# Will this change to a Trainium2 kernel pass its check?

The kernel runs 3 model parts in a row (pythia1b, helium, granmoe) on the 8 cores of one Trainium2 chip. It is written with Tile and Bass and kept as a source tree under src/, which a build step joins into one file. The check builds it, runs it in the instruction-level simulator with the race detector on, and compares the outputs with a reference. The source before the change passes.

## The change

~~~diff
--- a/src/common/rows.py
+++ b/src/common/rows.py
@@ -10,12 +10,17 @@
     there = evacuate.copy(k, nc.vector, bank, done, out, src)
     s.frees(done, *(own[j] for j in which))
     s.frees(there, rows)
-def send(k, dst, src, cols=slice(0, 256)):
-    k.x.send_home(dst[:, :, :, :], lambda r: [(dst[:, t, r, cols], src[:, t, 0, cols]) for t in range(2)])
+def send(k, dst, src):
+    k.x.send_home(dst[:, :, :, :], lambda r: [(dst[:, t, r, :], src[:, t, 0, :]) for t in range(2)])
 def send_tiles(k, rows):
     k.x.send_home(rows[:], lambda r: [(rows[:, t, j, r], rows[:, t, j, 0]) for t in range(2) for j in range(2)])
 def store(k, engines, stores):
     for _ in k.x.at_home(*engines):
         for queue, rows, out in stores:
-            queue.dma_start(out=out.rearrange("(t p) n -> p t n", p=Q), in_=rows)
+            if len(rows.shape) == 3 and len(out.shape) == 2:
+                out = out.rearrange("(t p) n -> p t n", p=Q)
+            queue.dma_start(out=out, in_=rows)
+def halves(queues, tensors, out):
+    tiles = out.rearrange("(t p) (r j f) -> t p r j f", p=Q, j=2, f=P)
+    return [(queues[t], rows[:, t], tiles[t, :, :, j]) for j, rows in enumerate(tensors) for t in range(2)]
 
--- a/src/granmoe/norm.py
+++ b/src/granmoe/norm.py
@@ -1,26 +1,12 @@
 from src.common import rms, setup
 from src.common.names import ACT, ALU
-from src.common.order import wait
 from src.granmoe.config import EPS, K, ROWS
-from src.helium.config import LAST
 def rows(k, s):
-    nc, p, he = k.nc, k.gr, k.he
+    nc, p = k.nc, k.gr
     nc.scalar.preload_act_table(ACT.Sqrt)
-    bank = k.banks.next(s)
-    wait(nc.tensor, bank.free)
-    out = bank.f[:, 0:K * ROWS]
-    for r in range(8):
-        nc.tensor.matmul(out, lhsT=k.use(k.ident)[:], rhs=he.last_recv[:, r, :, :], start=r == 0, stop=False, skip_group_check=True)
-    for j in range(2):
-        inst = nc.tensor.matmul(out.rearrange("p (r j t) -> p r j t", r=4, j=2)[:, :, j, :], lhsT=k.ident[:], rhs=k.py.y[j][:, 0:4, LAST], start=False, stop=j == 1, skip_group_check=True)
-    done = k.pe.up(inst)
-    wait(nc.vector, done)
-    bank.free = there = k.dve.up(nc.vector.tensor_copy(out=p.y1[:], in_=out))
-    wait(nc.scalar, there)
     squared = k.act.up(nc.scalar.activation(out=p.sq[:], in_=p.y1[:], func=ACT.Square))
     gain = setup.columns(k, "granmoe_g_a", K).unsqueeze(2).to_broadcast([128, K, ROWS])
-    h = k.dve.up(nc.vector.tensor_tensor(out=p.h[:], in0=p.y1[:], in1=gain, op=ALU.mult), after=there)
-    s.frees(done, he.last_recv, *k.py.y)
+    h = k.dve.up(nc.vector.tensor_tensor(out=p.h[:], in0=p.y1[:], in1=gain, op=ALU.mult))
     s.frees(h, p.y1, p.h)
     s.frees(squared, p.y1)
     return h, squared
--- a/src/granmoe/plan.py
+++ b/src/granmoe/plan.py
@@ -13,7 +13,7 @@
         self.keys = [a("hm", 3072 * j, f"g_keys{j}", [P, 24, 64], BF, (8, 9)) for j in range(3)]
         self.v = [a("att", 5376 + 3072 * j, f"g_v{j}", [P, 24, 64], BF, (5, 10)) for j in range(3)]
         self.kt = a("early", 0, "g_kt", [P, PAIRS, KEYS], BF, (9, 10))
-        self.y1 = a("early", 14336, "g_y1", [P, K, ROWS], BF, (10, 11))
+        self.y1 = a("small", 0, "g_y1", [P, K, ROWS], BF, (0, 11))
         self.sq = a("early", 14720, "g_sq", [P, K, ROWS], BF, (10, 10))
         self.h = a("early", 15104, "g_h", [P, K, ROWS], BF, (10, 10))
         self.root = a("early", 15488, "g_root", [P, ROWS], F32, (10, 10))
--- a/src/helium/down.py
+++ b/src/helium/down.py
@@ -1,17 +1,14 @@
-from src.common import evacuate, matmul
+from src.common import matmul
 from src.common.names import ALU, P
 from src.common.order import wait
-from src.helium.config import FF, LAST, ROWS
+from src.helium.config import FF, ROWS
 def tile(k, s, d):
     nc, p = k.nc, k.he
     bank = k.banks.next(s)
     pairs = [(p.w_down[f // 2][0:n, f % 2, d * P:(d + 1) * P], p.hid[f][0:n]) for f, n in enumerate(FF)]
-    done = ready = matmul.group(k, bank, bank.f[:, 0:ROWS], pairs)
-    if d < 8:
-        ready = evacuate.copy(k, nc.scalar, bank, done, p.last[:, d, :], bank.f[:, LAST])
-        s.frees(ready, p.last)
+    done = matmul.group(k, bank, bank.f[:, 0:ROWS], pairs)
     row, part = k.py.y[d % 2], p.part[d // 8]
-    wait(nc.vector, ready)
+    wait(nc.vector, done)
     bank.free = k.dve.up(nc.vector.scalar_tensor_tensor(out=part[:, d % 8, :], in0=row[:, d // 2, :], scalar=0.125, in1=bank.f[:, 0:ROWS], op0=ALU.mult, op1=ALU.add))
     s.frees(bank.free, part, row)
     return done
--- a/src/helium/plan.py
+++ b/src/helium/plan.py
@@ -18,8 +18,6 @@
         self.hid = [a("hid", 384 * f, f"h_hid{f}", [P, ROWS], BF, (8, 9)) for f in range(len(FF))]
         self.part = [a("part", 6144 + 3072 * j, f"h_part{j}", [P, 8, ROWS], BF, (9, 10)) for j in range(2)]
         self.recv = [a("late", 3072 * j, f"h_recv{j}", [P, 8, ROWS], BF, (9, 11)) for j in range(2)]
-        self.last = a("small", 11520, "last_part", [P, 8, 24], BF, (9, 10))
-        self.last_recv = a("small", 0, "last_recv", [P, 8, 8, 24], BF, (0, 10))
         self.own = [a("small", 7680 + 384 * j, f"h_own{j}", [P, ROWS], BF, (10, 11)) for j in range(2)]
         self.rows = a("mlp", 8192, "h_rows", [96, 2, 2, 8, P], BF, (10, 11))
 
--- a/src/pythia1b/plan.py
+++ b/src/pythia1b/plan.py
@@ -36,6 +36,6 @@
         self.y = [a("late", 6144 + 3072 * j, f"y{j}", [P, 8, HALF], BF, (0, 10)) for j in range(2)]
         self.own = [[a("small", 6144 + 768 * (1 - h) + 384 * j, f"own{h}{j}", [P, HALF], BF, (5, 11)) for j in range(2)] for h in range(2)]
         self.acc = a("small", 9472, "acc", [P, HALF], F32, (6, 6))
-        self.rows = [a("mlp", 16384, "rows0", [Q, 2, 8, 256], BF, (10, 11)), a("small", 8448, "rows1", [Q, 2, 1, 256], BF, (6, 11))]
+        self.rows = [[a("mlp", 16384 + 4096 * j, f"rows0{j}", [Q, 2, 8, P], BF, (10, 11)) for j in range(2)], a("small", 8448, "rows1", [Q, 2, 1, 256], BF, (6, 11))]
         self.late_rows = k.nc.dram_tensor("late_rows", [Q, 2, 8, 256], BF)
 
--- a/src/schedule.py
+++ b/src/schedule.py
@@ -7,6 +7,7 @@
 from src.granmoe import rotation, scores as granmoe_scores
 from src.granmoe.plan import Plan as GranmoePlan
 from src.helium import down as helium_down, fold as helium_fold, gate, load as helium_load, norm as helium_norm
+from src.helium.config import LAST
 from src.helium.plan import Plan as HeliumPlan
 from src.pythia1b import down, fold, load, mix, norm, project, scores, tables, up
 from src.pythia1b.config import EARLY, LATE
@@ -16,7 +17,7 @@
     k = Kernel(tc, ins, outs)
     setup.place(k)
     k.py, k.he, k.gr = PythiaPlan(k), HeliumPlan(k), GranmoePlan(k)
-    targets = [*k.py.recv[LATE], *k.py.recv[EARLY], *k.py.y, k.he.last_recv, *k.he.recv, k.gr.recv, k.he.rows, k.py.rows[EARLY]]
+    targets = [*k.py.recv[LATE], *k.py.recv[EARLY], *k.py.y, k.gr.y1, *k.he.recv, k.gr.recv, k.he.rows, *k.py.rows[EARLY]]
     with tc.manual_schedule():
         k.nc.gpsimd.memset(k.gr.recv[:], 0.0)
         k.x = Exchange(k, [t[:] for t in targets] + [k.py.late_rows[:, :, :, :]], 17)
@@ -104,7 +105,6 @@
     with Section(k) as s:
         down.tiles(k, s, EARLY, EVEN[5:6])
         helium_down.tiles(k, s, range(8))
-    k.x.send(k.he.last_recv[:], k.he.last[:], repeat="R p d t -> S p R d t")
     k.x.scatter_parts(k.he.recv[0][:], k.he.part[0][:])
     with Section(k) as s:
         helium_down.tiles(k, s, range(8, 16))
@@ -113,50 +113,49 @@
 def granmoe(k):
     p, he = k.py, k.he
     with Section(k) as s:
-        down.tiles(k, s, EARLY, EVEN[6:])
+        down.tiles(k, s, EARLY, EVEN[6:7])
+        helium_fold.tile(k, s, 0)
+        down.tiles(k, s, EARLY, EVEN[7:])
+    k.x.send(k.gr.y1[:], he.own[0][:, LAST], repeat="R p t -> S p R t")
+    k.x.scatter_parts(p.recv[EARLY][0][:], p.part[EARLY][0][:])
     out = k.outs[0]
     rows.store(k, [ENG.SP], [(k.nc.sync, p.rows[LATE][:, :, 0], out[192:384, 0:256]),
                             (k.nc.sync, p.late_rows[:, :, 1:8].rearrange("p t r f -> p t (r f)"), out[192:384, 256:])])
     with Section(k) as s:
+        down.tiles(k, s, EARLY, ODD[:4])
+        h, squared = granmoe_norm.rows(k, s)
+        root = granmoe_norm.root(k, s, squared)
+        there = granmoe_project.emit(k, s, h, root)
+        down.tiles(k, s, EARLY, ODD[4:5])
+        new, _ = granmoe_project.turn(k, s, there)
+        down.tiles(k, s, EARLY, ODD[5:])
         helium_fold.arrived(k, s)
-    k.x.scatter_parts(p.recv[EARLY][0][:], p.part[EARLY][0][:])
+    k.x.scatter_parts(p.recv[EARLY][1][:], p.part[EARLY][1][:])
     with Section(k) as s:
         keys.pairs(k, s, range(12))
-        down.tiles(k, s, EARLY, ODD[:5])
-        folded = [helium_fold.tile(k, s, j) for j in range(2)]
-        h, squared = granmoe_norm.rows(k, s)
-        down.tiles(k, s, EARLY, ODD[5:6])
-        root = granmoe_norm.root(k, s, squared)
-        there = granmoe_project.emit(k, s, h, root)
-        rows.turn(k, s, he.own, (0, 1), he.rows, he.rows[:, :, :, 0], *folded)
-        down.tiles(k, s, EARLY, ODD[6:7])
+        there = granmoe_scores.emit(k, s)
+        folded = helium_fold.tile(k, s, 1)
+        rows.turn(k, s, he.own, (0, 1), he.rows, he.rows[:, :, :, 0], folded)
     rows.send_tiles(k, he.rows)
     with Section(k) as s:
-        new, _ = granmoe_project.turn(k, s, there)
-        down.tiles(k, s, EARLY, ODD[7:8])
-    k.x.scatter_parts(p.recv[EARLY][1][:], p.part[EARLY][1][:])
-    with Section(k) as s:
-        there = granmoe_scores.emit(k, s)
         folded = fold.tile(k, s, EARLY, 0)
-        warm.fill(k, s, 10)
         there = granmoe_mix.turn(k, s, there)
-        rows.turn(k, s, p.own[EARLY], (0,), p.rows[EARLY], p.rows[EARLY][:, :, 0, 0:128], folded)
-    rows.send(k, p.rows[EARLY], p.rows[EARLY], slice(0, 128))
+        rows.turn(k, s, p.own[EARLY], (0,), p.rows[EARLY][0], p.rows[EARLY][0][:, :, 0], folded)
+    rows.send(k, p.rows[EARLY][0], p.rows[EARLY][0])
     with Section(k) as s:
         there = granmoe_mix.values(k, s, there, new)
-        warm.fill(k, s, 5)
+        folded = fold.tile(k, s, EARLY, 1)
         output.project(k, s, there)
     output.send(k)
+    with Section(k) as s:
+        rows.turn(k, s, p.own[EARLY], (1,), p.rows[EARLY][1], p.rows[EARLY][1][:, :, 0], folded)
+    rows.send(k, p.rows[EARLY][1], p.rows[EARLY][1])
 def ends(k):
     p = k.py
     with Section(k) as s:
-        folded = fold.tile(k, s, EARLY, 1)
-        rows.turn(k, s, p.own[EARLY], (1,), p.rows[EARLY], p.rows[EARLY][:, :, 0, 128:256], folded)
-    rows.send(k, p.rows[EARLY], p.rows[EARLY], slice(128, 256))
-    with Section(k) as s:
-        warm.fill(k, s, 16)
+        warm.fill(k, s, 24)
         output.finish(k, s)
     k.nc.scalar.dma_start(out=k.outs[2][:, :], in_=k.gr.rows[:])
     rows.store(k, [ENG.SP], [(k.nc.sync, k.he.rows[:].rearrange("p t j r f -> p t (j r f)"), k.outs[1][:, :]),
-                            (k.nc.sync, p.rows[EARLY][:].rearrange("p t r f -> p t (r f)"), k.outs[0][0:192, :])])
+                            *rows.halves([k.nc.sync] * 2, p.rows[EARLY], k.outs[0][0:192, :])])
 
~~~

## Review

The change moves y1 of granmoe into region small at offset 0 as a receive target, drops last_recv, and reorders src/schedule.py. What does the schedule before the change import, and what does it order?

~~~text
$ cat -n src/schedule.py | sed -n '1,80p'
1	from src.common import rows, setup, warm
2	from src.common.exchange import Exchange
3	from src.common.kernel import Kernel
4	from src.common.names import ACT, ENG
5	from src.common.order import Section, wait
6	from src.granmoe import keys, load as granmoe_load, mix as granmoe_mix, norm as granmoe_norm, output, project as granmoe_project
7	from src.granmoe import rotation, scores as granmoe_scores
8	from src.granmoe.plan import Plan as GranmoePlan
9	from src.helium import down as helium_down, fold as helium_fold, gate, load as helium_load, norm as helium_norm
10	from src.helium.plan import Plan as HeliumPlan
11	from src.pythia1b import down, fold, load, mix, norm, project, scores, tables, up
12	from src.pythia1b.config import EARLY, LATE
13	from src.pythia1b.plan import Plan as PythiaPlan
14	EVEN, ODD = range(0, 16, 2), range(1, 16, 2)
15	def run(tc, ins, outs):
16	    k = Kernel(tc, ins, outs)
17	    setup.place(k)
18	    k.py, k.he, k.gr = PythiaPlan(k), HeliumPlan(k), GranmoePlan(k)
19	    targets = [*k.py.recv[LATE], *k.py.recv[EARLY], *k.py.y, k.he.last_recv, *k.he.recv, k.gr.recv, k.he.rows, k.py.rows[EARLY]]
20	    with tc.manual_schedule():
21	        k.nc.gpsimd.memset(k.gr.recv[:], 0.0)
22	        k.x = Exchange(k, [t[:] for t in targets] + [k.py.late_rows[:, :, :, :]], 17)
23	        first_rows(k)
24	        attention_and_late_rows(k)
25	        late_exchange(k)
26	        helium(k)
27	        granmoe(k)
28	        ends(k)
29	        k.x.close()
30	    k.arena.close()
31	def first_rows(k):
32	    weights = load.weights(k)
33	    setup.early(k)
34	    with Section(k) as s:
35	        load.rows(k, s)
36	        k.nc.scalar.preload_act_table(ACT.Sqrt)
37	        k.stream.batch(s, k.small[0], k.vectors[0].loads(), k.nc.scalar)
38	        k.stream.batch(s, k.small[1], k.vectors[1].loads(), k.nc.sync)
39	        k.stream.run(s, weights[:8])
40	        k.stream.batch(s, k.small[5], load.angles(k) + granmoe_load.angles(k), k.nc.sync)
41	        k.stream.run(s, weights[8:])
42	        norm.emit(k, s)
43	    load.residual(k)
44	    project.emit(k)
45	    rotation.emit(k)
46	def attention_and_late_rows(k):
47	    p = k.py
48	    with Section(k) as s:
49	        k.stream.run(s, helium_load.gate_up(k, 0))
50	        scores.emit(k, s)
51	        up.tiles(k, s, LATE, (0, 1, 2))
52	        mix.turn(k, s, LATE)
53	        up.tiles(k, s, LATE, (3,))
54	        mix.values(k, s, LATE)
55	        up.tiles(k, s, LATE, (4,))
56	        mix.turn(k, s, EARLY)
57	        up.tiles(k, s, LATE, (5,))
58	        mix.values(k, s, EARLY)
59	        up.tiles(k, s, LATE, (6, 7))
60	        s.frees(k.mark["scores"], p.q, p.k)
61	    with Section(k) as s:
62	        tables.residual(k, s)
63	    for j, which in enumerate((EVEN, ODD)):
64	        with Section(k) as s:
65	            down.tiles(k, s, LATE, which)
66	        k.x.scatter_parts(p.recv[LATE][j][:], p.part[LATE][j][:])
67	def late_exchange(k):
68	    p = k.py
69	    with Section(k) as s:
70	        up.tiles(k, s, EARLY, (0,))
71	        wait(k.nc.vector, k.mark["hid", EARLY, 0])
72	        fold.tile_on_dve(k, s, LATE, 0)
73	        up.tiles(k, s, EARLY, (1, 2, 3, 4))
74	    k.x.gather_tiles(p.y[0][:], p.own[LATE][0][:])
75	    with Section(k) as s:
76	        fold.tile(k, s, LATE, 1)
77	    k.x.gather_tiles(p.y[1][:], p.own[LATE][1][:])
78	    with Section(k) as s:
79	        up.tiles(k, s, EARLY, (5, 6))
80	        wait(k.nc.sync, k.mark["hid", EARLY, 6])
~~~

The schedule takes Exchange from src/common/exchange.py (line 2), and the diff feeds it with targets and sends. How do send, scatter_parts, send_home and at_home count semaphores and guard targets?

~~~text
$ cat -n src/common/exchange.py | sed -n '1,70p'
1	from concourse import bass
2	from concourse.replica_groups import get_cc_xor_peer_info
3	from src.common.names import CORES, ENG
4	ALL = [list(range(CORES))]
5	ARMS = 128
6	class Exchange:
7	    def __init__(self, k, targets, slots):
8	        self.k = k
9	        self.guard = k.tc.collective(replica_groups=ALL, shared_outs=targets, sems=slots)
10	        self.cc = self.guard.__enter__()
11	        self.slot = 0
12	    def close(self):
13	        self.guard.__exit__(None, None, None)
14	    def send(self, dst, src, **pattern):
15	        sem = self.cc.sems[self.slot]
16	        self.slot += 1
17	        inc = self.cc.remote_dma_broadcast_einops(dst, src, remote_sem=sem, **pattern)
18	        self.cc.wait_inc(sem, inc, acquire=[dst])
19	    def scatter_parts(self, dst, src):
20	        self.send(dst, src, rearrange="R p S t -> S p R t")
21	    def gather_tiles(self, dst, src):
22	        self.send(dst, src, repeat="R p t -> S p R t")
23	    def send_home(self, whole, pairs):
24	        sem = self.cc.sems[self.slot]
25	        self.slot += 1
26	        for arm in self.k.tc.SwitchCoreId([ENG.Pool], n=ARMS):
27	            rank = arm.logical % CORES
28	            if rank:
29	                peer = get_cc_xor_peer_info(arm.logical, rank)
30	                to = dict(rid=peer.peer_routing_id, pnc=peer.peer_pid, write_sem=sem.sem)
31	                pieces = [([bass.Src(src)], [bass.Dst(dst, **to)]) for dst, src in pairs(rank)]
32	                self.cc.remote_dma_fused([bass.RemoteDMATransfer(dma_engine_mask=peer.peer_dma_mask, pieces=pieces)])
33	            else:
34	                masks = (get_cc_xor_peer_info(arm.logical + r, r).peer_dma_mask for r in range(1, CORES))
35	                self.cc.wait_inc(sem, sum(mask.bit_count() for mask in masks), acquire=[whole])
36	    def at_home(self, *engines):
37	        for arm in self.k.tc.SwitchCoreId(engines, n=ARMS):
38	            if arm.logical % CORES == 0:
39	                yield
~~~

Exchange answered: lines 14-18 take one slot per send and wait through wait_inc with acquire of dst; send_home does so at line 35 for rank 0. How does src/common/order.py define wait, Count, Section and frees, and at what point does a freed tensor get released?

~~~text
$ cat -n src/common/order.py | sed -n '1,60p'
1	class Count:
2	    def __init__(self, tc, name):
3	        self.name, self.sem = name, tc.alloc_semaphore(name)
4	        self.n = 0
5	        self.entry = 0
6	        self.seen = {}
7	    def up(self, inst, after=None, by=1):
8	        if after is not None and after[1] > after[0].entry:
9	            inst.wait_op(after[0].sem, after[1] - after[0].entry, "sem-ge")
10	        inst.then_inc(self.sem, by)
11	        self.n += by
12	        return self, self.n
13	def wait(engine, *marks):
14	    for mark in marks:
15	        if mark is None:
16	            continue
17	        count, value = mark
18	        if value > count.entry and value > count.seen.get(engine, 0):
19	            engine.wait_ge(count.sem, value - count.entry)
20	            count.seen[engine] = value
21	class Section:
22	    def __init__(self, k):
23	        self.k, self.done, self.last, self.constants = k, {}, {}, {}
24	    def __enter__(self):
25	        for count in self.k.counts:
26	            count.entry = count.n
27	            count.seen = {}
28	        self.guard = self.k.tc.tile_critical(done=self.done)
29	        self.guard.__enter__()
30	        self.banks = {}
31	        self.k.section = self
32	        return self
33	    def frees(self, mark, *tensors):
34	        count, value = mark
35	        assert value > count.entry, "a mark from before this section"
36	        for t in tensors:
37	            before = self.last.get((t.name, count.name))
38	            self.last[t.name, count.name] = (count, max(value, before[1] if before else 0), t)
39	    def __exit__(self, *exc):
40	        if exc[0] is None:
41	            for bank in self.banks.values():
42	                if bank.free is not None and bank.free[1] > bank.free[0].entry:
43	                    self.frees(bank.free, bank.tensor)
44	            for count, value, t in self.last.values():
45	                self.done.setdefault((count.sem, value - count.entry), []).append(t[:])
46	            for count in self.k.counts:
47	                if count.n > count.entry:
48	                    self.done.setdefault((count.sem, count.n - count.entry), [])
49	            if self.done:
50	                self.done[next(iter(self.done))].extend(t[:] for t in self.constants.values())
51	            self.k.section = None
52	        return self.guard.__exit__(*exc)
~~~

The order code answered: a mark with value at or below count.entry is skipped (line 18), and Section exit hands tensors named in frees to tile_critical (lines 44-50). Hazards: scores.emit now shares a Section with keys.pairs, mix.turn leaves the Section of scores.emit, y1 loses its copy and wait. What does src/granmoe/scores.py wait for and free?

~~~text
$ cat -n src/granmoe/scores.py | sed -n '1,60p'
1	from src.common import matmul, softmax
2	from src.granmoe.config import KEYS, PAIRS
3	def emit(k, s, *marks):
4	    p = k.gr
5	    bank = k.banks.next(s)
6	    out = bank.f[0:48, 0:KEYS]
7	    done = matmul.group(k, bank, out, [(p.qb[:, 48 * i:48 * i + 48], p.kt[:, i, :]) for i in range(PAIRS)], *marks)
8	    there = softmax.rows(k, bank, done, out, p.p[:], p.soft)
9	    s.frees(done, p.qb, p.kt)
10	    s.frees(there, p.p, p.soft)
11	    return there
~~~

Which tensor does src/granmoe/keys.py write in pairs and pad, with which engine, and does it return or record a mark that a reader in the same Section could wait for?

~~~text
$ cat -n src/granmoe/keys.py | sed -n '1,60p'
1	from src.common import evacuate
2	from src.common.names import P
3	from src.common.order import wait
4	from src.granmoe.config import TILES
5	def pair(k, s, i):
6	    nc, p = k.nc, k.gr
7	    bank = k.banks.next(s)
8	    wait(nc.tensor, bank.free)
9	    for j, n in TILES:
10	        src = p.keys[j][:, 2 * i:2 * i + 2, :].rearrange("p b e -> p (b e)")
11	        inst = nc.tensor.matmul(bank.f[:, P * j:P * j + n], lhsT=src, rhs=k.use(k.ident)[:, 0:n], start=True, stop=True)
12	    done = k.pe.up(inst)
13	    there = evacuate.copy(k, nc.scalar if i % 2 else nc.vector, bank, done, p.kt[:, i, 0:320], bank.f[:, 0:320])
14	    s.frees(done, *p.keys)
15	    s.frees(there, p.kt)
16	def pad(k, s):
17	    t = k.gr.keys[2]
18	    s.frees(k.pool.up(k.nc.gpsimd.memset(t[64:128], 0.0)), t)
19	def pairs(k, s, which):
20	    for i in which:
21	        pair(k, s, i)
~~~

Scores lines 3-10 answered: emit hands its *marks on to matmul.group, the change passes none, and pair in keys.py returns no mark of its kt write. What do matmul.group, evacuate.copy and transpose.into in src/common wait for?

~~~text
$ grep -rnE 'def |wait\(|bank\.free|after=|return|\.up\(|next\(' src/common
src/common/evacuate.py:3:def copy(k, engine, bank, ready, out, in_):
src/common/evacuate.py:4:    wait(engine, ready)
src/common/evacuate.py:6:        bank.free = k.act.up(engine.copy(out=out, in_=in_))
src/common/evacuate.py:8:        bank.free = k.dve.up(engine.tensor_copy(out=out, in_=in_))
src/common/evacuate.py:9:    return bank.free
src/common/evacuate.py:10:def add_column(k, engine, bank, ready, out, in_, column):
src/common/evacuate.py:11:    wait(engine, ready)
src/common/evacuate.py:13:        bank.free = k.act.up(engine.activation(out=out, in_=in_, func=ACT.Identity, bias=column, scale=1.0))
src/common/evacuate.py:15:        bank.free = k.dve.up(engine.tensor_scalar_add(out, in_, column))
src/common/evacuate.py:16:    return bank.free
src/common/evacuate.py:17:def add_tensor(k, bank, ready, out, in_, other, column=None):
src/common/evacuate.py:19:    wait(nc.vector, ready)
src/common/evacuate.py:24:    bank.free = k.dve.up(inst)
src/common/evacuate.py:25:    return bank.free
src/common/evacuate.py:26:def add_then_scale(k, bank, ready, out, in_, column, factor):
src/common/evacuate.py:27:    wait(k.nc.vector, ready)
src/common/evacuate.py:28:    bank.free = k.dve.up(k.nc.vector.tensor_scalar(out=out, in0=in_, scalar1=column, scalar2=factor, op0=ALU.add, op1=ALU.mult))
src/common/evacuate.py:29:    return bank.free
src/common/transpose.py:2:def into(k, bank, pairs, rows, *marks):
src/common/transpose.py:4:    wait(nc.tensor, bank.free, *marks)
src/common/transpose.py:7:    return k.pe.up(inst)
src/common/warm.py:3:def fill(k, s, n):
src/common/warm.py:4:    bank = k.banks.next(s)
src/common/warm.py:6:    wait(k.nc.tensor, bank.free)
src/common/warm.py:9:    bank.free = k.pe.up(inst)
src/common/arena.py:16:    def __init__(self, nc):
src/common/arena.py:26:    def close(self):
src/common/arena.py:28:    def place(self, region, at, name, shape, dtype, phases):
src/common/arena.py:38:        return self.nc.alloc_sbuf_tensor_at(name, shape, dtype, offset=self.base + lo)
src/common/banks.py:3:    def __init__(self, nc, i):
src/common/banks.py:9:    def __init__(self, nc):
src/common/banks.py:12:    def next(self, section):
src/common/banks.py:16:        return bank
src/common/stream.py:4:    def __init__(self, k):
src/common/stream.py:9:    def load(self, s, tensor, dst, src, queue=None):
src/common/stream.py:13:        wait(queue, self.last[i])
src/common/stream.py:14:        self.last[i] = self.lanes[i].up(queue.dma_start(out=dst, in_=src), by=16)
src/common/stream.py:16:        return self.last[i]
src/common/stream.py:17:    def batch(self, s, count, loads, queue):
src/common/stream.py:19:            mark = count.up(queue.dma_start(out=dst, in_=src), by=16)
(117 lines in all)
~~~

How many banks does src/common/banks.py rotate, in what order does next hand them out, and which earlier pair would the bank of scores.emit have served?

~~~text
$ cat -n src/common/banks.py | sed -n '1,40p'
1	from src.common.names import BF, F32, P
2	class Bank:
3	    def __init__(self, nc, i):
4	        self.tensor = nc.alloc_psum_tensor(f"bank{i}", [P, 512], F32)
5	        self.f = self.tensor[:]
6	        self.b = self.tensor[:].bitcast(BF)
7	        self.free = None
8	class Banks:
9	    def __init__(self, nc):
10	        self.ring = [Bank(nc, i) for i in range(8)]
11	        self.turn = 0
12	    def next(self, section):
13	        bank = self.ring[self.turn % 8]
14	        self.turn += 1
15	        section.banks[bank.tensor.name] = bank
16	        return bank
~~~

Banks line 10 gives a ring of 8, so emit after 12 pairs takes the bank of pair 4. What do the docs pages say of the race detector and of dependencies inside a critical section?

~~~text
$ grep -rnE '[Rr]ace|uninit|critical' docs
(library or docs, not printed)
~~~

The docs grep pointed to Tile's Critical sections. Does src/common/matmul.py group add any wait besides bank.free and the marks that its caller passes?

~~~text
$ cat -n src/common/matmul.py | sed -n '1,20p'
1	from src.common.order import wait
2	def group(k, bank, out, pairs, *marks):
3	    nc = k.nc
4	    wait(nc.tensor, bank.free, *marks)
5	    last = len(pairs) - 1
6	    for i, (left, right) in enumerate(pairs):
7	        inst = nc.tensor.matmul(out, lhsT=left, rhs=right, start=i == 0, stop=i == last)
8	    return k.pe.up(inst)
~~~

matmul.py line 4 waits for bank.free and the passed marks and nothing else, so kt is uncovered for later pairs. Which lines of the Tile page describe Critical sections and their entry waits?

~~~text
$ grep -rnE 'tile_critical|Critical sections' docs/trainium-docs/programming-models/02-tile.md
(library or docs, not printed)
~~~

The grep pointed to lines 116-140 of 02-tile.md. By line 118 there, Tile does not order a section body's own instructions against each other. What does the text say of entry waits, of done, and of which engines wait for outside writers such as the arrival of y1?

~~~text
$ cat -n docs/trainium-docs/programming-models/02-tile.md | sed -n '116,176p'
(library or docs, not printed)
~~~

Line 118 of 02-tile.md and item 2 leave order inside a body to the kernel; with done=, line 153 makes earlier writers outside the body, such as y1's arrival, Tile's task. Which engine and count does src/common/evacuate.py copy use for a scalar and for a vector argument, so that the marks of even and odd pairs are certain?

~~~text
$ cat -n src/common/evacuate.py | sed -n '1,12p'
1	from src.common.names import ACT, ALU
2	from src.common.order import wait
3	def copy(k, engine, bank, ready, out, in_):
4	    wait(engine, ready)
5	    if engine is k.nc.scalar:
6	        bank.free = k.act.up(engine.copy(out=out, in_=in_))
7	    else:
8	        bank.free = k.dve.up(engine.tensor_copy(out=out, in_=in_))
9	    return bank.free
10	def add_column(k, engine, bank, ready, out, in_, column):
11	    wait(engine, ready)
12	    if engine is k.nc.scalar:
~~~

evacuate.py lines 5-9 count odd pairs on ACT and even pairs on DVE. Remaining question: does the check report the unordered reads of kt in scores.emit?

## Verdict

1. The change puts granmoe_scores.emit, without marks, into the Section of keys.pairs(range(12)). Before, it stood in a later Section, and Tile ordered kt, listed in done=, at the boundary (02-tile.md line 153).
2. Tile does not order one body's own instructions against each other (line 118). In keys.py, pair returns no mark of its kt write; scores.py line 7 waits for bank.free and passed marks (matmul.py line 4).
3. The ring has 8 banks (banks.py line 10). Pair i waits for pair i-8; emit, the 13th user, waits for pair 4 on DVE. The last ACT wait on PE is pair 3, from pair 11. PE therefore reads kt of pairs 5 to 11 while ACT (5, 7, 9, 11) and DVE (6, 8, 10) writes are unordered. This likely fires.
4. y1: its arrival is outside work that Tile orders (line 153, with done=). Small 0 was last_recv's.
5. mix.turn across Sections: scores.py line 10 frees p.p, so Tile orders it.
6. Slots: one send removed, one added. Cycles of waits were not excluded; a foreign or stale read of kt is possible, but the race weighs most.

Forecast: data race.

## The check

~~~text
tile_stack_pythia1b_helium_granmoe.py: 49 modules, 1369 lines
E   concourse.bass_interp.WorkerRaceCondition: Worker process crashed during simulation: 1 (exit code 1), 2 (exit code 1), 3 (exit code 1), 4 (exit code 1), 5 (exit code 1), 6 (exit code 1), 7 (exit code 1), 8 (exit code 1)
E   Worker 1 raised bass_rust.PsumBankConflict: PSUM bank conflict (core 0): PE WRITE(bank5) and the earlier DVE READ(bank5) both use PSUM bank 5, partitions 0-31, and nothing orders them: the earlier instruction is DVE instruction #186 and engine PE is only synchronized with DVE instructions through #184. Two engines may not access one 2048-byte PSUM bank within the same 32-partition quadrant at the same time, reads included and whether or not their bytes overlap (here partitions 0-63 on DVE and 0-127 on PE): the bank is one single-ported RAM per partition and the hardware does not arbitrate. On trn2 the NEFF runs to completion and NRT reports TRAINIUM_NC_ERROR_TYPE_PSUM_COLLISION (NRT_EXEC_COMPLETED_WITH_ERR, code 1004), a colliding read can return corrupted data and a colliding Activation or DVE write is mostly dropped; measured for every pairing of a PE write, an Activation read or write and a DVE read or write in one block, clean across quadrants and across banks. Order the two with a semaphore wait, or put them on different banks. (neuron-cc's scheduler fences such pairs, in a 
E   Prior Instruction I-2495 : DVE TensorCopy out=[dt.bfloat16@timed_kernel/g_kt_224_set+320:[[3852, 64], [321, 12]]] in=[dt.float32@bank5_set+48:[[512, 64], [2, 12]]]  update:S[dve]++1 layer=timed_kernel
E   Current Instruction I-2572 :  PE Matmult wait:S[act]>=72 out=[dt.float32@bank5_set:[[512, 128], [1, 128]]] in=[dt.bfloat16@timed_kernel/ident_94_set:[[128, 128], [1, 128]], dt.bfloat16@timed_kernel/g_keys0_218_set+384:[[1536, 128], [1, 128]]] start_tensor_calc=True stop_tensor_calc=True tile_size=(128, 128) tile_position=(0, 0)  layer=timed_kernel
E   Prior READ AP: PhysicalAccessPattern(ap=[[512, 64], [2, 12]], offset=48, dtype=dt.float32, dynamic_ap_info=None, memref='bank5', memsetref='bank5_set', shape_register=None, bass_ap=None)
E   Current WRITE AP: PhysicalAccessPattern(ap=[[512, 128], [1, 128]], offset=0, dtype=dt.float32, dynamic_ap_info=None, memref='bank5', memsetref='bank5_set', shape_register=None, bass_ap=None)
E   Prior Instruction Traceback:
E     File "test_sim_stack_pythia1b_helium_granmoe.py", line 1161, in test_tile_stack_pythia1b_helium_granmoe
E       _rtest()
E     File "test_sim_stack_pythia1b_helium_granmoe.py", line 867, in test_tile_stack_pythia1b_helium_granmoe
E       _ret = tile_stack_pythia1b_helium_granmoe_kernel(tc, ins, outs)
E     File "src/main.py:15, in tile_stack_pythia1b_helium_granmoe_kernel
E       schedule__run(tc, ins, outs)
E     File "src/schedule.py:28, in schedule__run
E       schedule__granmoe(k)
E     File "src/schedule.py:130, in schedule__granmoe
E       new, _ = granmoe_project__turn(k, s, there)
E     File "src/granmoe/project.py:38, in granmoe_project__turn
E       marks.append(count.up(copy(out=p.kt[r, :, 320], in_=src)))
E   Current Instruction Traceback:
E     File "test_sim_stack_pythia1b_helium_granmoe.py", line 1161, in test_tile_stack_pythia1b_helium_granmoe
E       _rtest()
E     File "test_sim_stack_pythia1b_helium_granmoe.py", line 867, in test_tile_stack_pythia1b_helium_granmoe
E       _ret = tile_stack_pythia1b_helium_granmoe_kernel(tc, ins, outs)
E     File "src/main.py:15, in tile_stack_pythia1b_helium_granmoe_kernel
E       schedule__run(tc, ins, outs)
E     File "src/schedule.py:28, in schedule__run
E       schedule__granmoe(k)
E     File "src/schedule.py:135, in schedule__granmoe
E       granmoe_keys__pairs(k, s, range(12))
E     File "src/granmoe/keys.py:21, in granmoe_keys__pairs
E       granmoe_keys__pair(k, s, i)
E     File "src/granmoe/keys.py:11, in granmoe_keys__pair
E       inst = nc.tensor.matmul(bank.f[:, common_names__P * j:common_names__P * j + n], lhsT=src, rhs=k.use(k.ident)[:, 0:n], start=True, stop=True)
E   (The other workers' errors are in this exception's `raised`, and on stderr.)
1 failed
~~~

## Finding the cause

The check named a PsumBankConflict on bank5 between the DVE copy at project.py line 38 and pair 3's PE write, not the kt race that was foreseen. Do the other workers in check.log report that same pair or another one, such as kt?

~~~text
$ grep -rnE 'Worker [0-9]+ raised|RaceCondition|PsumBankConflict|potentially conflicting|Current Instruction I-|Prior Instruction I-' check.log
461:E   concourse.bass_interp.WorkerRaceCondition: Worker process crashed during simulation: 1 (exit code 1), 2 (exit code 1), 3 (exit code 1), 4 (exit code 1), 5 (exit code 1), 6 (exit code 1), 7 (exit code 1), 8 (exit code 1)
462:E   Worker 1 raised bass_rust.PsumBankConflict: PSUM bank conflict (core 0): PE WRITE(bank5) and the earlier DVE READ(bank5) both use PSUM bank 5, partitions 0-31, and nothing orders them: the earlier instruction is DVE instruction #186 and engine PE is only synchronized with DVE instructions through #184. Two engi
464:E   Prior Instruction I-2495 : DVE TensorCopy out=[dt.bfloat16@timed_kernel/g_kt_224_set+320:[[3852, 64], [321, 12]]] in=[dt.float32@bank5_set+48:[[512, 64], [2, 12]]]  update:S[dve]++1 layer=timed_kernel
465:E   Current Instruction I-2572 :  PE Matmult wait:S[act]>=72 out=[dt.float32@bank5_set:[[512, 128], [1, 128]]] in=[dt.bfloat16@timed_kernel/ident_94_set:[[128, 128], [1, 128]], dt.bfloat16@timed_kernel/g_keys0_218_set+384:[[1536, 128], [1, 128]]] start_tensor_calc=True stop_tensor_calc=True tile_size=(128, 128) til
~~~

check.log answered: eight workers crashed, and the one report among the matched lines, worker 1's, sets DVE at project.py line 38 against PE at keys.py line 11; no race on kt is among them. Does src/granmoe/output.py hold another bank that two engines read while bank.free keeps one mark?

~~~text
$ cat -n src/granmoe/output.py | sed -n '1,50p'
1	from src.common import evacuate, fold, matmul, transpose
2	from src.common.names import ALU, P
3	from src.common.order import wait
4	from src.granmoe.config import K, RESIDUAL, ROWS
5	def zeros(k, s):
6	    nc, p = k.nc, k.gr
7	    k.mark["qb0"] = k.dve.up(nc.vector.memset(p.qb[:], 0.0))
8	    k.mark["mix0"] = k.dve.up(nc.vector.memset(p.mix[:], 0.0))
9	    s.frees(k.mark["qb0"], p.qb)
10	    s.frees(k.mark["mix0"], p.mix)
11	def project(k, s, there):
12	    nc, p = k.nc, k.gr
13	    bank = k.banks.next(s)
14	    for d in range(K):
15	        done = matmul.group(k, bank, bank.f[:, ROWS * d:ROWS * (d + 1)], [(p.w_o[:, g, P * d:P * (d + 1)], p.mix[:, g, :]) for g in range(2)], there)
16	    sent = evacuate.copy(k, nc.vector, bank, done, p.recv[:, 0], bank.f[:, 0:K * ROWS])
17	    s.frees(done, p.mix, p.w_o)
18	    s.frees(sent, p.recv)
19	def send(k):
20	    recv = k.gr.recv
21	    k.x.send_home(recv[:], lambda r: [(recv[:, r], recv[:, 0])])
22	def finish(k, s):
23	    nc, p = k.nc, k.gr
24	    bank = k.banks.next(s)
25	    done = fold.parts(k, bank, bank.f[:, 0:K * ROWS], [p.recv[:, r, :] for r in range(8)])
26	    wait(nc.vector, done)
27	    summed = bank.f[:, 0:K * ROWS].rearrange("p (c b) -> p c b", c=K)
28	    bank.free = there = k.dve.up(nc.vector.scalar_tensor_tensor(out=p.y2[:], in0=summed, scalar=RESIDUAL, in1=p.y1[:], op0=ALU.mult, op1=ALU.add))
29	    s.frees(done, p.recv)
30	    s.frees(there, p.y1, p.y2)
31	    for h, engine in enumerate((nc.scalar, nc.vector)):
32	        bank = k.banks.next(s)
33	        pairs = [(bank.b[0:ROWS, P * c:P * (c + 1)], p.y2[:, 4 * h + c, :]) for c in range(4)]
34	        turned = transpose.into(k, bank, pairs, P, there)
35	        s.frees(turned, p.y2)
36	        s.frees(evacuate.copy(k, engine, bank, turned, p.rows[:, 512 * h:512 * h + 512], bank.b[0:ROWS, 0:512]), p.rows)
~~~

Which banks and counts do the tile functions of src/pythia1b/down.py take, so that the three tiles of ODD[5:] between turn and pairs can be counted in the ring?

~~~text
$ cat -n src/pythia1b/down.py | sed -n '1,30p'
1	from src.common import evacuate, matmul
2	from src.common.names import P
3	from src.pythia1b.config import FF_TILES, HALF, HEAD_TILES
4	def tile(k, s, half, d, engine):
5	    nc, p = k.nc, k.py
6	    bank = k.banks.next(s)
7	    cols = slice(d * P, (d + 1) * P)
8	    pairs = [(p.w_o[:, m, cols], p.mix[half][:, m, :]) for m in range(HEAD_TILES)]
9	    pairs += [(p.w_down[f // 2][:, f % 2, cols], p.hid[half][f][:]) for f in range(FF_TILES)]
10	    done = matmul.group(k, bank, bank.f[:, 0:HALF], pairs)
11	    there = evacuate.copy(k, engine or (nc.scalar if d // 2 % 2 else nc.vector), bank, done, p.part[half][d % 2][:, d // 2, :], bank.f[:, 0:HALF])
12	    s.frees(there, p.part[half][d % 2])
13	    k.mark["down"] = there
14	    return done
15	def tiles(k, s, half, which, engine=None):
16	    p = k.py
17	    for d in which:
18	        done = tile(k, s, half, d, engine)
19	    s.frees(done, p.w_o, *p.w_down, p.mix[half], *p.hid[half])
~~~

Which lines of src/ set bank.free from a list of marks or hold bank tensors in frees, so that a second mark for one bank has a precedent?

~~~text
$ grep -rnE 'bank\.free = |bank\.tensor|vbank\.free|marks\[' src
src/common/evacuate.py:6:        bank.free = k.act.up(engine.copy(out=out, in_=in_))
src/common/evacuate.py:8:        bank.free = k.dve.up(engine.tensor_copy(out=out, in_=in_))
src/common/evacuate.py:13:        bank.free = k.act.up(engine.activation(out=out, in_=in_, func=ACT.Identity, bias=column, scale=1.0))
src/common/evacuate.py:15:        bank.free = k.dve.up(engine.tensor_scalar_add(out, in_, column))
src/common/evacuate.py:24:    bank.free = k.dve.up(inst)
src/common/evacuate.py:28:    bank.free = k.dve.up(k.nc.vector.tensor_scalar(out=out, in0=in_, scalar1=column, scalar2=factor, op0=ALU.add, op1=ALU.mult))
src/common/warm.py:9:    bank.free = k.pe.up(inst)
src/common/banks.py:15:        section.banks[bank.tensor.name] = bank
src/common/order.py:43:                    self.frees(bank.free, bank.tensor)
src/common/rms.py:12:    bank.free = k.act.up(nc.scalar.activation(out=out, in_=sums, func=ACT.Sqrt, bias=eps, scale=1.0 / features))
src/common/softmax.py:12:    bank.free = k.act.up(nc.scalar.activation(out=out, in_=scores, func=ACT.Exp, bias=stat[:, 0:1], scale=scale, accum_out=stat[:, 1:2]))
src/pythia1b/norm.py:57:            turn(k, s, i, h, marks[h], readers[h])
src/pythia1b/project.py:17:        wait(nc.tensor, marks and marks[c])
src/pythia1b/up.py:11:    bank.free = k.act.up(nc.scalar.activation(out=p.hid[half][f][:], in_=bank.f[:, 0:HALF], func=ACT.Gelu_apprx_tanh, bias=k.col("pythia1b_b_up", f), scale=1.0))
src/pythia1b/rotary.py:12:    bank.free = k.dve.up(nc.vector.tensor_tensor(out=p.turn[:, 1, :], in0=bank.f[0:TURNED, 0:ROWS], in1=p.sin[:], op=ALU.mult))
src/granmoe/mix.py:30:    bank.free = there
src/granmoe/output.py:28:    bank.free = there = k.dve.up(nc.vector.scalar_tensor_tensor(out=p.y2[:], in0=summed, scalar=RESIDUAL, in1=p.y1[:], op0=ALU.mult, op1=ALU.add))
src/granmoe/project.py:12:    bank.free = k.dve.up(nc.vector.tensor_tensor(out=p.qkv[:], in0=bank.f[:, 0:2 * ROWS].rearrange("p (i b) -> p i b", i=2), in1=factors, op=ALU.mult))
src/granmoe/project.py:24:    wait(nc.tensor, vbank.free)
src/granmoe/project.py:27:    vbank.free = k.act.up(nc.scalar.copy(out=p.vn[:], in_=vbank.b[0:ROWS, 0:64]))
src/granmoe/project.py:28:    wait(nc.sync, vbank.free)
src/granmoe/project.py:39:        s.frees(marks[-1], p.qb, p.kt)
src/granmoe/project.py:40:    bank.free = marks[1]
src/granmoe/project.py:43:    s.frees(vbank.free, p.vn)
src/helium/down.py:12:    bank.free = k.dve.up(nc.vector.scalar_tensor_tensor(out=part[:, d % 8, :], in0=row[:, d // 2, :], scalar=0.125, in1=bank.f[:, 0:ROWS], op0=ALU.mult, op1=ALU.add))
src/helium/norm.py:10:        s.frees(marks[-1], k.py.y[j])
~~~

How does softmax.rows in src/common read its bank, and with which final mark does it free it?

~~~text
$ grep -rnE 'wait\(|\.up\(|def |return' src/common/softmax.py
3:def rows(k, bank, ready, scores, out, stat, scale=1.0):
5:    wait(nc.vector, ready)
7:        m = k.dve.up(nc.vector.reduce_max(out=stat[:, 0:1], in_=scores, axis=AX.X, negate=True))
9:        m = k.dve.up(nc.vector.reduce_max(out=stat[:, 3:4], in_=scores, axis=AX.X))
10:        m = k.dve.up(nc.vector.tensor_scalar_mul(stat[:, 0:1], stat[:, 3:4], -scale), after=m)
11:    wait(nc.scalar, m)
12:    bank.free = k.act.up(nc.scalar.activation(out=out, in_=scores, func=ACT.Exp, bias=stat[:, 0:1], scale=scale, accum_out=stat[:, 1:2]))
13:    wait(nc.vector, bank.free)
14:    m = k.dve.up(nc.vector.reciprocal(out=stat[:, 2:3], in_=stat[:, 1:2]))
15:    return k.dve.up(nc.vector.tensor_scalar_mul(out, out, stat[:, 2:3]), after=m)
~~~

output.py, down.py and softmax.py answered: each bank read there ends with one final mark behind its other readers, and down takes one bank per tile; project.py line 40 keeps the ACT mark alone for two readers. Does listing the bank at both marks remove the conflict on bank5?

The message names bank5: the DVE copy at project.py line 38 (DVE #186) reads it, and the matmul of pair 3 (keys.py line 11) overwrites it, with PE ordered behind DVE #184. turn reads one bank with DVE (marks[0]) and ACT (marks[1]), but line 40 sets bank.free to marks[1]. Section exit (order.py lines 41-43) therefore lists the bank at the ACT count, hence PE's wait act>=72. The changed schedule.py lines 130-135 put turn's two banks, three tiles of ODD[5:] and then the pairs in sequence: with turn at ring position x, vbank is x+1, the tiles x+2 to x+4, pairs 0 to 2 x+5 to x+7, pair 3 x+8, the same bank in a ring of 8. Moving the pairs behind turn exposed the missing DVE mark.

~~~diff
--- a/src/granmoe/project.py
+++ b/src/granmoe/project.py
@@ -36,7 +36,7 @@
         count.up(copy(out=p.qb[r].rearrange("p (b c) -> p b c", c=52)[:, :, 2 * d:2 * d + 2], in_=src))
         src = bank.f[r, 2 * ROWS:3 * ROWS].rearrange("p (b d) -> p b d", d=2)[:, :, d]
         marks.append(count.up(copy(out=p.kt[r, :, 320], in_=src)))
-        s.frees(marks[-1], p.qb, p.kt)
+        s.frees(marks[-1], p.qb, p.kt, bank.tensor)
     bank.free = marks[1]
     s.frees(done, p.rot, p.qkv)
     s.frees(vdone, p.qkv)
~~~

The conflict on bank5 should be gone, since Tile then waits for the DVE count too. The check likely still fails: scores.emit reads kt of pairs 5 to 11 in the Section that writes it, without marks, so a race or a foreign read of g_kt is expected.

~~~text
tile_stack_pythia1b_helium_granmoe.py: 49 modules, 1369 lines
E   concourse.bass_interp.WorkerRaceCondition: Worker process crashed during simulation: 1 (exit code 1), 2 (exit code 1), 3 (exit code 1), 4 (exit code 1), 5 (exit code 1), 6 (exit code 1), 7 (exit code 1), 8 (exit code 1)
E   Worker 1 raised bass_rust.RaceCondition: Single-core race (core 0)
E   READ(timed_kernel/g_kt_224) without proper synchronization with prior op WRITE(timed_kernel/g_kt_224) which is Activation instruction #84, but this READ is only synchronized with Activation instructions through #83.
E   Prior Instruction I-2586 : ACT TensorCopy wait:S[pe]>=120 out=[dt.bfloat16@timed_kernel/g_kt_224_set+1605:[[3852, 128], [1, 320]]] in=[dt.float32@bank7_set:[[512, 128], [1, 320]]]  update:S[act]++1 layer=timed_kernel
E   Current Instruction I-2627 :  PE Matmult out=[dt.float32@bank6_set:[[512, 48], [1, 321]]] in=[dt.bfloat16@timed_kernel/g_kt_224_set+1605:[[3852, 128], [1, 321]], dt.bfloat16@timed_kernel/g_qb_230_set+240:[[624, 128], [1, 48]]] start_tensor_calc=False stop_tensor_calc=False tile_size=(128, 64) tile_position=(0, 0)  layer=timed_kernel
E   Prior WRITE AP: PhysicalAccessPattern(ap=[[3852, 128], [1, 320]], offset=1605, dtype=dt.bfloat16, dynamic_ap_info=None, memref='timed_kernel/g_kt_224', memsetref='timed_kernel/g_kt_224_set', shape_register=None, bass_ap=None)
E   Current READ AP: PhysicalAccessPattern(ap=[[3852, 128], [1, 321]], offset=1605, dtype=dt.bfloat16, dynamic_ap_info=None, memref='timed_kernel/g_kt_224', memsetref='timed_kernel/g_kt_224_set', shape_register=None, bass_ap=None)
E   Shadow view of prior WRITE:1449
E   Shadow view of current READ:1481
E   Prior Instruction Traceback:
E     File "test_sim_stack_pythia1b_helium_granmoe.py", line 1161, in test_tile_stack_pythia1b_helium_granmoe
E       _rtest()
E     File "test_sim_stack_pythia1b_helium_granmoe.py", line 867, in test_tile_stack_pythia1b_helium_granmoe
E       _ret = tile_stack_pythia1b_helium_granmoe_kernel(tc, ins, outs)
E     File "src/main.py:15, in tile_stack_pythia1b_helium_granmoe_kernel
E       schedule__run(tc, ins, outs)
E     File "src/schedule.py:28, in schedule__run
E       schedule__granmoe(k)
E     File "src/schedule.py:135, in schedule__granmoe
E       granmoe_keys__pairs(k, s, range(12))
E     File "src/granmoe/keys.py:21, in granmoe_keys__pairs
E       granmoe_keys__pair(k, s, i)
E     File "src/granmoe/keys.py:13, in granmoe_keys__pair
E       there = common_evacuate__copy(k, nc.scalar if i % 2 else nc.vector, bank, done, p.kt[:, i, 0:320], bank.f[:, 0:320])
E     File "src/common/evacuate.py:6, in common_evacuate__copy
E       bank.free = k.act.up(engine.copy(out=out, in_=in_))
E   Current Instruction Traceback:
E     File "test_sim_stack_pythia1b_helium_granmoe.py", line 1161, in test_tile_stack_pythia1b_helium_granmoe
E       _rtest()
E     File "test_sim_stack_pythia1b_helium_granmoe.py", line 867, in test_tile_stack_pythia1b_helium_granmoe
E       _ret = tile_stack_pythia1b_helium_granmoe_kernel(tc, ins, outs)
E     File "src/main.py:15, in tile_stack_pythia1b_helium_granmoe_kernel
E       schedule__run(tc, ins, outs)
E     File "src/schedule.py:28, in schedule__run
E       schedule__granmoe(k)
E     File "src/schedule.py:136, in schedule__granmoe
E       there = granmoe_scores__emit(k, s)
E     File "src/granmoe/scores.py:7, in granmoe_scores__emit
E       done = common_matmul__group(k, bank, out, [(p.qb[:, 48 * i:48 * i + 48], p.kt[:, i, :]) for i in range(granmoe_config__PAIRS)], *marks)
E     File "src/common/matmul.py:7, in common_matmul__group
E       inst = nc.tensor.matmul(out, lhsT=left, rhs=right, start=i == 0, stop=i == last)
E   caused by RuntimeError: in instruction I-2627: OpDebugInfo(OpDebugInfoData { op_name: None, tensorizer_id: None, filename: Some("tile_stack_pythia1b_helium_granmoe.py"), lineno: Some(607), bass_funcname: Some("common_matmul__group"), kernel_name: Some("test_tile_stack_pythia1b_helium_granmoe:timed_kernel"), 
E   (The other workers' errors are in this exception's `raised`, and on stderr.)
1 failed
~~~

The conflict on bank5 is gone, and the foreseen race fired: the read of kt by PE at offset 1605 is 5 times 321, so pair 5, behind ACT #83 while the write is ACT #84. Do marks of the last DVE and ACT pair cure it?

The message names g_kt: the matmul of scores.py line 7 (I-2627) reads pair 5 (offset 1605 = 5 x 321), while ACT #84 (keys.py line 13, I-2586) writes it and PE is ordered behind ACT #83. The changed schedule.py lines 135 and 136 put emit into the Section of keys.pairs without marks; before, emit had a later Section, at whose edge Tile ordered kt. Tile does not order one Section's own instructions against each other, pair returns no mark, and with emit called without marks, matmul.py line 4 waits for bank.free alone. The bank of emit is that of pair 4, on DVE, and PE's last ACT wait is for pair 3, through pair 11's bank. Pairs 5 to 11 are thus unordered; the last even pair (10, DVE) and last odd pair (11, ACT) cover both engines.

~~~diff
--- a/src/granmoe/keys.py
+++ b/src/granmoe/keys.py
@@ -13,10 +13,10 @@
     there = evacuate.copy(k, nc.scalar if i % 2 else nc.vector, bank, done, p.kt[:, i, 0:320], bank.f[:, 0:320])
     s.frees(done, *p.keys)
     s.frees(there, p.kt)
+    return there
 def pad(k, s):
     t = k.gr.keys[2]
     s.frees(k.pool.up(k.nc.gpsimd.memset(t[64:128], 0.0)), t)
 def pairs(k, s, which):
-    for i in which:
-        pair(k, s, i)
+    return [pair(k, s, i) for i in which][-2:]
 
--- a/src/schedule.py
+++ b/src/schedule.py
@@ -132,8 +132,8 @@
         helium_fold.arrived(k, s)
     k.x.scatter_parts(p.recv[EARLY][1][:], p.part[EARLY][1][:])
     with Section(k) as s:
-        keys.pairs(k, s, range(12))
-        there = granmoe_scores.emit(k, s)
+        made = keys.pairs(k, s, range(12))
+        there = granmoe_scores.emit(k, s, *made)
         folded = helium_fold.tile(k, s, 1)
         rows.turn(k, s, he.own, (0, 1), he.rows, he.rows[:, :, :, 0], folded)
     rows.send_tiles(k, he.rows)
~~~

The race on g_kt should be gone, since PE then waits for the copies of pairs 10 and 11 before the scores. The check likely passes; what is still open is the order of scatter EARLY 0 ahead of arrived and the unread part of region small.

~~~text
tile_stack_pythia1b_helium_granmoe.py: 49 modules, 1369 lines
Relative error of output 0 in the simulator: 4.121e-03
Relative error of output 1 in the simulator: 4.930e-03
Relative error of output 2 in the simulator: 5.028e-03
1 passed
~~~

The fix was run again with one part left out at a time (lines of the changed kernel):
- src/granmoe/keys.py:16: needed; without it: E   concourse.bass_interp.WorkerRaceCondition: Worker process crashed during simulation: 1 (exit code 1), 2 (exit code 1), 3 (exit code 1), 4 (exit code 1), 5 (exit code 1), 6 (exit code 1), 7 (exit c
- src/granmoe/keys.py:20: needed; without it: E   TypeError: Value after * must be an iterable, not NoneType
- src/granmoe/project.py:39: needed; without it: E   concourse.bass_interp.WorkerRaceCondition: Worker process crashed during simulation: 1 (exit code 1), 2 (exit code 1), 3 (exit code 1), 4 (exit code 1), 5 (exit code 1), 6 (exit code 1), 7 (exit c
- src/schedule.py:135: needed; without it: E   concourse.bass_interp.WorkerRaceCondition: Worker process crashed during simulation: 1 (exit code 1), 2 (exit code 1), 3 (exit code 1), 4 (exit code 1), 5 (exit code 1), 6 (exit code 1), 7 (exit c

## Why

Two orders were missing. In src/granmoe/project.py, turn reads one bank with DVE and ACT, but line 40 keeps the ACT mark alone. With the pairs behind turn, pair 3's PE write to bank5 met the unordered DVE read: PsumBankConflict. Listing the bank at both marks removed it. The next run raised RaceCondition on g_kt: scores.emit, now in the Section of keys.pairs, read pair 5 behind ACT #83 while ACT #84 wrote it. Passing the marks of pairs 10 and 11 made the check pass.

Verdict item 3 followed bank reuse only from pair 0 on; pair 3 also reused turn's bank, and that conflict came first.

In these runs PE's kt reads held with the pairs' writes in an earlier Section, or in the same one with those marks, and failed there without them.

Read before the verdict: src/schedule.py:1-80, src/common/exchange.py:1-70, src/common/order.py:1-60, src/granmoe/scores.py:1-60, src/granmoe/keys.py:1-60, src/common/banks.py:1-40, src/common/matmul.py:1-20, docs/trainium-docs/programming-models/02-tile.md:116-176, src/common/evacuate.py:1-12.
